# Will this change to a Trainium2 kernel pass its check?

The kernel runs 3 model parts in a row (gemma1b, dsv2, olmo1) on the 8 cores of one Trainium2 chip. It is written with Tile and Bass and kept as a source tree under src/, which a build step joins into one file. The check builds it, runs it in the instruction-level simulator with the race detector on, and compares the outputs with a reference. The source before the change passes.

## The change

~~~diff
--- a/src/common/consts.py
+++ b/src/common/consts.py
@@ -40,6 +40,7 @@
     k.m["consts"] = first.mark()
     for name, value in (("ones", 1.0), ("twos", 2.0), ("over512", 2.0**-9), ("over2048", 2.0**-11)):
         k.m[name] = k.pool.done(nc.gpsimd.memset(sb.tiny(name, [128, 128], BF)[:], value))
+    nc.gpsimd.memset(sb.tiny("minus_half", [128, 1], F32)[:], -0.5)
     k.m["eps"] = k.pool.done(nc.gpsimd.memset(sb.tiny("eps", [128, 1], F32)[:], 1e-6))
 def first_gain(k):
     k.g["g_a"] = k.sb.tiny("g_a", [128, 9], F32)[:]
--- a/src/dsv2/config.py
+++ b/src/dsv2/config.py
@@ -1,6 +1,7 @@
 TOKENS, D, FF = 256, 2048, 684
 YT = 9
 SCALE = 0.093819419
+EPS = 1e-6
 HIDDEN = [(128 * j, min(128, FF - 128 * j)) for j in range(6)]
 PAD = 128 * 6 - FF
 GROUPS = ((0, 48), (48, 80), (128, 128))
--- a/src/dsv2/inputs.py
+++ b/src/dsv2/inputs.py
@@ -27,9 +27,9 @@
     for rows in (slice(32, 64), slice(64, 128)):
         k.pool.wait(k.pool.last)
         k.m["d_down zeros"] = k.pool.done(k.nc.gpsimd.memset(k.sb["d_down"][rows, 5, :], 0.0))
-def load_down(k, after):
-    down, n = k.ins["dsv2_w_down"], HIDDEN[-1][1]
-    for j in range(5):
-        k.m.setdefault("d_down", []).append(k.stream.load(k.sb["d_down"][:, j : j + 1, :], tiles(down, j, j + 1), after))
-    k.m["d_down"].append(k.stream.load(k.sb["d_down"][0:n, 5, :], down[640:684, :], k.m["d_down zeros"]))
+def load_down(k, hidden, after):
+    for j in hidden:
+        rows = 128 if j < 5 else HIDDEN[5][1]
+        src = k.ins["dsv2_w_down"][128 * j : 128 * j + rows, :]
+        k.m.setdefault("d_down", []).append(k.stream.load(k.sb["d_down"][0:rows, j, :], src, [after, k.m["d_down zeros"]]))
 
--- a/src/dsv2/out.py
+++ b/src/dsv2/out.py
@@ -1,8 +1,8 @@
 import concourse.bass as bass
 from src.common.kit import ALU, F32, I32, X
 from src.common.norms import over_tokens, squares
-from src.common.ops import copy, mm, rsqrt, tt
-from src.dsv2.config import YT
+from src.common.ops import copy, mm, ts, tt
+from src.dsv2.config import EPS, YT
 def _cols(g):
     return slice(128 * g, 128 * g + 128)
 def w_o(k, g, bank):
@@ -39,8 +39,10 @@
     k.dve.wait(k.m["xg", g])
     parts = sb[f"xg{g}"].bitcast(F32)[:, :, 128:129].rearrange("p r c -> p c r")
     a = k.dve.done(k.nc.vector.tensor_reduce(out=total[:], in_=parts, axis=X, op=ALU.add))
-    k.act.wait(a, k.m["eps"])
-    a = rsqrt(k, scale[:], scale[:], total[:], 1.0 / 2048, sb["eps"][:])
+    k.dve.wait(a)
+    a = ts(k.dve, total[:], total[:], 1.0 / 2048, ALU.mult, EPS, ALU.add)
+    k.pool.wait(a, k.pool.last)
+    a = tt(k.pool, scale[:], total[:], sb["minus_half"][:], ALU.pow)
     k.pe.wait(a, k.m["ident_f"], k.banks.free[bank])
     t = mm(k, k.banks.acc(bank, 128, 128), scale[:].to_broadcast([128, 128]), sb["ident_f"][:], True, True, mark=True)
     k.dve.wait(t)
--- a/src/schedule.py
+++ b/src/schedule.py
@@ -146,35 +146,36 @@
         o_keys.turn_half(k, n // 2, n % 2, banks[n % 2], n % 2 == 1)
 def stream_for_mlp(k, part):
     if part == 0:
-        for k0 in (4, 8, 12):
-            d_inputs.load_up(k, "gate", k0, k0 + 4, k.m["yr", 0])
-        return
-    if part == 1:
-        for k0 in (0, 4, 8, 12):
-            d_inputs.load_up(k, "up", k0, k0 + 4, k.m["kvT", 1])
-        k.m["kT free"] = k.m["up done", 2]
-        return
-    d_inputs.load_down(k, k.m["xg", 0])
+        for k0 in (4, 8):
+            d_inputs.load_up(k, "gate", k0, k0 + 4, k.m["y", 0])
+    elif part == 1:
+        for name, k0 in (("gate", 12), ("up", 0), ("up", 4), ("up", 8), ("up", 12)):
+            d_inputs.load_up(k, name, k0, k0 + 4, k.m["kvT", 0])
+    elif part == 2:
+        d_inputs.load_down(k, range(3), k.m["d_mix", 0])
+    else:
+        d_inputs.load_down(k, (3, 4, 5), k.m["xg", 0])
 def dsv2_attention(k):
     project.latents(k, 0, 4)
     project.rotate_keys(k, 0, 3)
     queries(k, 0, (5, 6, 7))
     gemma1b_down(k, 2)
-    finish.rows(k, 0, (3, 4))
-    project.latents(k, 1, 4)
-    project.rotate_keys(k, 1, 3)
-    queries(k, 1, (5, 6, 7))
     stream_for_mlp(k, 1)
     lift_half(k, 0, (4, 5, 2, 3))
     d_attend.scores(k, 0, 0, 6)
     d_attend.scores(k, 0, 1, 7)
     d_attend.softmax(k, 0, (6, 7))
-    warm(k, 6, 0)
+    project.latents(k, 1, 4)
+    project.rotate_keys(k, 1, 3)
+    queries(k, 1, (5, 0, 1))
     d_attend.turn_probs(k, 0, 0, 2)
     d_attend.turn_probs(k, 0, 1, 3)
     d_attend.mix(k, 0, 0, 6)
     d_attend.mix(k, 0, 1, 7)
+    finish.rows(k, 0, (4, 5))
     lift_half(k, 1, (4, 5, 0, 1))
+    stream_for_mlp(k, 2)
+    k.m["kT free"] = k.m["up done", 2]
     for chunk, free in ((0, k.m["query", 1, 1]), (1, k.m["query", 1, 1]), (2, [k.m["kn", 1, 1], k.m["d_v", 1]])):
         o_inputs.load_keys(k, chunk, free)
     d_attend.scores(k, 1, 0, 4)
@@ -192,7 +193,7 @@
     d_out.send(k, 0, 2)
     turn_keys(k, (0, 1), 1, 2, 3)
     d_out.w_o(k, 1, 5)
-    stream_for_mlp(k, 2)
+    stream_for_mlp(k, 3)
     for chunk in (3, 4, 5):
         o_inputs.load_keys(k, chunk, k.m["d_out", 1] if chunk == 3 else k.m["keys read", chunk - 4])
     d_out.residual(k, 1, 5)
@@ -212,8 +213,8 @@
     def down(g, *quads, banks=(0, 1, 2, 3)):
         for n in quads:
             d_mlp.down(k, g, n // 2, n % 2, banks[n], n % 2 == 1)
+    act_tables.use(k, "silu")
     d_out.token_scales(k, 0, 5)
-    act_tables.use(k, "silu")
     for j in range(6):
         up(0, j)
     d_mlp.act(k, 0)
@@ -234,9 +235,9 @@
     o_inputs.load_wo(k, k.m["y1b", 0])
     up(1, 4)
     up(1, 5)
+    d_out.token_scales(k, 1, 4)
     d_mlp.act(k, 1)
     act_tables.use(k, "exp")
-    d_out.token_scales(k, 1, 4)
     up(2, 0)
     o_project.center(k, 4)
     down(1, 0, 1)
~~~

## Review

The diff moves weight loads and several steps in src/schedule.py, and the pool engine takes over the reciprocal root in src/dsv2/out.py. The hunks at lines 146 to 216 of src/schedule.py cover most of the reordering. Which steps and marks stand around stream_for_mlp and dsv2_attention, and which mark names does the old order use before the loads?

~~~text
$ cat -n src/schedule.py | sed -n '140,219p'
140	    lift.latent_scales(k, g, c)
141	    lift.values(k, g, d)
142	    lift.scale_keys(k, g, 0, a)
143	    lift.scale_keys(k, g, 1, b)
144	def turn_keys(k, banks, *halves):
145	    for n in halves:
146	        o_keys.turn_half(k, n // 2, n % 2, banks[n % 2], n % 2 == 1)
147	def stream_for_mlp(k, part):
148	    if part == 0:
149	        for k0 in (4, 8, 12):
150	            d_inputs.load_up(k, "gate", k0, k0 + 4, k.m["yr", 0])
151	        return
152	    if part == 1:
153	        for k0 in (0, 4, 8, 12):
154	            d_inputs.load_up(k, "up", k0, k0 + 4, k.m["kvT", 1])
155	        k.m["kT free"] = k.m["up done", 2]
156	        return
157	    d_inputs.load_down(k, k.m["xg", 0])
158	def dsv2_attention(k):
159	    project.latents(k, 0, 4)
160	    project.rotate_keys(k, 0, 3)
161	    queries(k, 0, (5, 6, 7))
162	    gemma1b_down(k, 2)
163	    finish.rows(k, 0, (3, 4))
164	    project.latents(k, 1, 4)
165	    project.rotate_keys(k, 1, 3)
166	    queries(k, 1, (5, 6, 7))
167	    stream_for_mlp(k, 1)
168	    lift_half(k, 0, (4, 5, 2, 3))
169	    d_attend.scores(k, 0, 0, 6)
170	    d_attend.scores(k, 0, 1, 7)
171	    d_attend.softmax(k, 0, (6, 7))
172	    warm(k, 6, 0)
173	    d_attend.turn_probs(k, 0, 0, 2)
174	    d_attend.turn_probs(k, 0, 1, 3)
175	    d_attend.mix(k, 0, 0, 6)
176	    d_attend.mix(k, 0, 1, 7)
177	    lift_half(k, 1, (4, 5, 0, 1))
178	    for chunk, free in ((0, k.m["query", 1, 1]), (1, k.m["query", 1, 1]), (2, [k.m["kn", 1, 1], k.m["d_v", 1]])):
179	        o_inputs.load_keys(k, chunk, free)
180	    d_attend.scores(k, 1, 0, 4)
181	    d_attend.scores(k, 1, 1, 5)
182	    d_attend.softmax(k, 1, (4, 5))
183	    finish.start(k, 2, 0)
184	    finish.end(k, 2, 1)
185	    d_attend.turn_probs(k, 1, 0, 2)
186	    d_attend.turn_probs(k, 1, 1, 3)
187	    d_attend.mix(k, 1, 0, 6)
188	    d_attend.mix(k, 1, 1, 7)
189	    d_out.w_o(k, 0, 4)
190	    d_out.residual(k, 0, 4)
191	    turn_keys(k, (0, 1), 0)
192	    d_out.send(k, 0, 2)
193	    turn_keys(k, (0, 1), 1, 2, 3)
194	    d_out.w_o(k, 1, 5)
195	    stream_for_mlp(k, 2)
196	    for chunk in (3, 4, 5):
197	        o_inputs.load_keys(k, chunk, k.m["d_out", 1] if chunk == 3 else k.m["keys read", chunk - 4])
198	    d_out.residual(k, 1, 5)
199	    turn_keys(k, (6, 7), 4)
200	    d_out.send(k, 1, 2)
201	    turn_keys(k, (6, 7), 5)
202	    finish.rows(k, 1, (2, 3))
203	    o_project.prepare(k)
204	    d_mlp.zero_rows(k)
205	def stream_for_olmo1(k):
206	    for i in range(3):
207	        for k0 in (0, 8):
208	            o_inputs.load_projection(k, i, k0, k0 + 8, ())
209	    o_inputs.load_values(k, 2, k.m["keys read", 2])
210	def dsv2_mlp_and_olmo1(k):
211	    up = lambda g, j: d_mlp.up_tile(k, g, j, UP[j % 2])
212	    def down(g, *quads, banks=(0, 1, 2, 3)):
213	        for n in quads:
214	            d_mlp.down(k, g, n // 2, n % 2, banks[n], n % 2 == 1)
215	    d_out.token_scales(k, 0, 5)
216	    act_tables.use(k, "silu")
217	    for j in range(6):
218	        up(0, j)
219	    d_mlp.act(k, 0)
~~~

Lines 147 to 157 of src/schedule.py show the old waits: "yr" 0 for gate, "kvT" 1 for up, "xg" 0 for d_down. The new ones are "y" 0, "kvT" 0, "d_mix" 0 and "xg" 0. The hazards are weights landing in bytes still read, and a mark read before it is set. From these names: where are d_down, gate, up and the marks set?

~~~text
$ grep -rnE 'd_down|d_gate|d_up\b|d_zeros|"y", |"yr"|"kvT"|"d_mix"|"kT free"|kT|up done' src
src/olmo1/plan.py:4:    row("B", 0, ("o_kT", [128, 96, 128], BF), ("o_w", [128, 16, 768], BF))
src/olmo1/attend.py:5:    k.pe.wait(k.m["o_q"], k.m["o_kT"], k.banks.free[bank] if first == 0 else None)
src/olmo1/attend.py:7:        k.m["o_S"] = mm(k, k.banks.acc(bank, 128, 1, pair), k.sb["o_kT"][:, pair, :], k.sb["o_q"][:, pair : pair + 1], True, True, mark=pair == last - 1)
src/olmo1/keys.py:10:    out, src = sb["o_kT"][:, pair : pair + 8, :].rearrange("p a s -> p (a s)"), k.banks.turn(bank, 128, 1024)
src/olmo1/keys.py:12:    lane.wait(t, k.m["kT free"])
src/olmo1/keys.py:14:    k.m.setdefault("o_kT", []).append(e)
src/gemma1b/inputs.py:23:def load_up(k, name, k0, k1, after=()):
src/gemma1b/inputs.py:26:def load_down(k, k0, k1, after=()):
src/gemma1b/mlp.py:26:    k.m["up done", g] = t
src/gemma1b/mlp.py:55:        k.m["y", g] = k.exchange.scatter(sb[f"y_dst{g}"][:], sb[f"y_src{g}"][:], "R p S k t -> S p R k t", after=[k.m["y part", g, i] for i in range(3)])
src/gemma1b/mlp.py:58:    k.pe.wait(k.m["y", g], k.banks.free[bank])
src/gemma1b/plan.py:12:             ("kT", [128, 2, 384], BF), ("qT", [128, 2, 192], BF), ("v", [128, 3, 256], BF), ("t1", [128, 2, 256], F32),
src/gemma1b/finish.py:25:    k.m["yr", g] = k.exchange.gather(sb[f"yr{g}"].bitcast(I32)[:].rearrange("p r a b -> p r (a b)"), src.bitcast(I32)[:].rearrange("p a b -> p (a b)"),
src/gemma1b/attend.py:7:    k.pe.wait(k.m["kT"], k.m["qT"][a], k.m["own"], k.banks.free[bank])
src/gemma1b/attend.py:11:        t = mm(k, s, sb["qT"][:, half, 128 * a : 128 * a + n], sb["kT"][:, half, :], False, half == 1, mark=half == 1)
src/schedule.py:26:        inputs.load_up(k, "w_gate", k0, k0 + 3)
src/schedule.py:58:    inputs.load_up(k, "w_up", 0, 3, k.pe.last)
src/schedule.py:59:    inputs.load_up(k, "w_up", 3, 6)
src/schedule.py:65:    inputs.load_up(k, "w_up", 6, 9, k.pe.last)
src/schedule.py:88:    inputs.load_down(k, 0, 3, k.m["hT", 0])
src/schedule.py:89:    inputs.load_down(k, 3, 7)
src/schedule.py:94:    d_inputs.load_up(k, "gate", 0, 4, done)
src/schedule.py:150:            d_inputs.load_up(k, "gate", k0, k0 + 4, k.m["yr", 0])
src/schedule.py:154:            d_inputs.load_up(k, "up", k0, k0 + 4, k.m["kvT", 1])
src/schedule.py:155:        k.m["kT free"] = k.m["up done", 2]
src/schedule.py:157:    d_inputs.load_down(k, k.m["xg", 0])
src/dsv2/inputs.py:18:def load_up(k, name, k0, k1, after):
src/dsv2/inputs.py:23:    for name in ("d_gate", "d_up"):
src/dsv2/inputs.py:29:        k.m["d_down zeros"] = k.pool.done(k.nc.gpsimd.memset(k.sb["d_down"][rows, 5, :], 0.0))
src/dsv2/inputs.py:30:def load_down(k, after):
src/dsv2/inputs.py:33:        k.m.setdefault("d_down", []).append(k.stream.load(k.sb["d_down"][:, j : j + 1, :], tiles(down, j, j + 1), after))
src/dsv2/inputs.py:34:    k.m["d_down"].append(k.stream.load(k.sb["d_down"][0:n, 5, :], down[640:684, :], k.m["d_down zeros"]))
src/dsv2/mlp.py:15:            k.m["d_zeros"] = k.pool.done(k.nc.gpsimd.memset(k.sb[f"d_hid{g}"][rows, 5, :], 0.0))
src/dsv2/mlp.py:18:    for w, bank, out in (("d_gate", banks[0], sb["d_a"]), ("d_up", banks[1], sb[f"d_hid{g}"])):
src/dsv2/mlp.py:20:        k.dve.wait(t, k.m["r2", half(g)[0]], k.m.get("d_a free"), k.m["d_zeros"])
src/dsv2/mlp.py:35:    k.pe.wait(k.m["d_down"], k.m["d_hid", g], k.banks.free[bank])
src/dsv2/mlp.py:39:            t = mm(k, y[:, s, :], sb["d_down"][:, j, 128 * m : 128 * m + 128], sb[f"d_hid{g}"][:, j, :], j == 0, j == 5, mark=j == 5)
src/dsv2/project.py:11:    k.pe.wait(k.m["yr", g], k.m["d_wkv"], k.banks.free[bank])
src/dsv2/project.py:16:    k.dve.wait(t, k.m["yr", g])
src/dsv2/project.py:19:    k.m["kvT", g] = k.exchange.gather(sb[f"kvT{g}"][:].rearrange("p (r t) -> p r t", r=8), sb[f"kv_src{g}"][:], "R p t -> S p R t", after=[e])
(51 lines in all)
~~~

Marks were shown: "y" at gemma1b/mlp.py line 55, "yr" at finish.py line 25, "kvT" at dsv2/project.py line 19; tile placements were cut off at 40 of 51 lines. The moved d_out.token_scales belongs to src/dsv2/out.py and d_mlp.act to src/dsv2/mlp.py, whose lines 15, 20 and 35 printed above. Which engine, tile and wait does act take around "r2", and who waits for d_down and its zeros?

~~~text
$ cat -n src/dsv2/mlp.py | sed -n '1,50p'
1	from src.common.kit import ACT, ALU
2	from src.common.ops import act_copy, activate, copy, mm, tt
3	from src.dsv2.config import FF, GROUPS, HIDDEN, half
4	def _product(k, g, j, w, bank):
5	    (_, n), (h, c0), h0 = GROUPS[g], half(g), HIDDEN[j][0]
6	    k.pe.wait(k.m["d_pad"], k.m[w], k.m["xg", h], k.banks.free[bank])
7	    for kt in range(16):
8	        t = mm(k, k.banks.acc(bank, 128, n), k.sb[w][:, FF * kt + h0 : FF * kt + h0 + 128], k.sb[f"xg{h}"][:, kt // 2, 128 * (kt % 2) + c0 : 128 * (kt % 2) + c0 + n],
9	               kt == 0, kt == 15, mark=kt == 15)
10	    return t
11	def zero_rows(k):
12	    for g in range(3):
13	        for rows in (slice(32, 64), slice(64, 128)):
14	            k.pool.wait(k.pool.last)
15	            k.m["d_zeros"] = k.pool.done(k.nc.gpsimd.memset(k.sb[f"d_hid{g}"][rows, 5, :], 0.0))
16	def up_tile(k, g, j, banks):
17	    sb, (c0, n), size = k.sb, GROUPS[g], HIDDEN[j][1]
18	    for w, bank, out in (("d_gate", banks[0], sb["d_a"]), ("d_up", banks[1], sb[f"d_hid{g}"])):
19	        t = _product(k, g, j, w, bank)
20	        k.dve.wait(t, k.m["r2", half(g)[0]], k.m.get("d_a free"), k.m["d_zeros"])
21	        k.m["d_ab", g] = k.banks.free[bank] = tt(k.dve, out[0:size, j, 0:n], k.banks.acc(bank, size, n), sb["r2"][0:size, c0 : c0 + n], ALU.mult)
22	def act(k, g):
23	    sb, n, size = k.sb, GROUPS[g][1], HIDDEN[-1][1]
24	    parts = ((slice(0, 128), slice(0, 5)), (slice(0, size), slice(5, 6)))
25	    k.act.wait(k.m["d_ab", g])
26	    for rows, tiles in parts:
27	        s = activate(k, sb["d_a"][rows, tiles, 0:n], sb["d_a"][rows, tiles, 0:n], ACT.Silu)
28	    k.dve.wait(s)
29	    for rows, tiles in parts:
30	        hid = sb[f"d_hid{g}"][rows, tiles, :]
31	        k.m["d_hid", g] = k.m["d_a free"] = tt(k.dve, hid, sb["d_a"][rows, tiles, 0:n], hid, ALU.mult)
32	def down(k, g, i, quad, bank, on_act):
33	    sb, n, src = k.sb, GROUPS[g][1], k.sb[f"d_y_src{g}"]
34	    y = k.banks.acc(bank, 128, 4 * n).rearrange("p (s t) -> p s t", s=4)
35	    k.pe.wait(k.m["d_down"], k.m["d_hid", g], k.banks.free[bank])
36	    for s in range(4):
37	        m = 2 * (4 * quad + s) + i
38	        for j in range(6):
39	            t = mm(k, y[:, s, :], sb["d_down"][:, j, 128 * m : 128 * m + 128], sb[f"d_hid{g}"][:, j, :], j == 0, j == 5, mark=j == 5)
40	    lane = k.act if on_act else k.dve
41	    lane.wait(t)
42	    out = src[:, 4 * quad : 4 * quad + 4, i, :]
43	    e = k.banks.free[bank] = act_copy(k, out, y) if on_act else copy(k.dve, out, y)
44	    k.m["d_y part", g, i, quad] = e
45	    if i and quad:
46	        parts = [k.m["d_y part", g, a, b] for a in (0, 1) for b in (0, 1)]
47	        k.m["d_y", g] = k.exchange.scatter(sb[f"d_y_dst{g}"][:], src[:], "R p S i t -> S p R i t", after=parts)
48	def finish(k, g, bank):
49	    sb, (c0, n) = k.sb, GROUPS[g]
50	    y = k.banks.acc(bank, 128, 2 * n)
~~~

In src/dsv2/mlp.py, act waits on the scalar engine for "d_ab" (line 25) and runs Silu (27); up_tile's DVE multiply waits for "r2" and "d_zeros" (20); down waits for "d_down" on PE (35), with no zeros mark. The memset of minus_half carries no done and is read after k.pool.wait(a, k.pool.last). What do wait, done and last record in the lane class?

~~~text
$ cat -n src/common/lanes.py | sed -n '1,60p'
1	class Mark:
2	    def __init__(self, sem, value):
3	        self.sem, self.value = sem, value
4	class Lane:
5	    def __init__(self, tc, eng, name):
6	        self.eng, self.name = eng, name
7	        self.sem = tc.alloc_semaphore(f"lane_{name}")
8	        self.count, self.seen = 0, {}
9	    def done(self, inst):
10	        inst.then_inc(self.sem, 1)
11	        self.count += 1
12	        self.last = Mark(self.sem, self.count)
13	        return self.last
14	    def wait(self, *marks):
15	        want = {}
16	        for m in flat(marks):
17	            if m.value > max(want.get(id(m.sem), (0,))[0], self.seen.get(id(m.sem), 0)):
18	                want[id(m.sem)] = (m.value, m.sem)
19	        for key, (value, sem) in want.items():
20	            self.eng.wait_ge(sem, value)
21	            self.seen[key] = value
22	def flat(marks):
23	    for m in marks:
24	        if m is None:
25	            continue
26	        if isinstance(m, (list, tuple)):
27	            yield from flat(m)
28	        else:
29	            yield m
~~~

Lines 9 to 21 of src/common/lanes.py show that done increments the lane semaphore and sets last, while wait issues wait_ge and skips values already seen; an unmarked memset adds no count. The diff's token_scales now waits a DVE value and pool.last. Which tiles does it touch, what follows the pool result, and where does "xg" originate in src/dsv2/out.py?

~~~text
$ cat -n src/dsv2/out.py | sed -n '6,56p'
6	def _cols(g):
7	    return slice(128 * g, 128 * g + 128)
8	def w_o(k, g, bank):
9	    sb = k.sb
10	    k.pe.wait(k.m["d_mix", g], k.m["loaded", "d_wo"], k.banks.free[bank])
11	    for m in (0, 1):
12	        for j in range(16):
13	            k.m["d_out", g] = mm(k, k.banks.acc(bank, 128, 128, 128 * m), sb["d_wo"][:, j, 128 * m : 128 * m + 128],
14	                                 sb[f"d_mix{g}"][:, j // 2, j % 2, :], j == 0, j == 15, mark=j == 15)
15	def residual(k, g, bank):
16	    sb, dve = k.sb, k.dve
17	    shape = lambda a: a.rearrange("p (r o t) -> p r o t", r=8, o=1)
18	    dve.wait(k.m["d_out", g], k.m["gains"])
19	    for m in (0, 1):
20	        x = sb[f"yr{g}"][:, :, bass.ds((k.dve_pid * 2 + m) % YT, 1), :]
21	        a = tt(dve, shape(sb["x2"][:, m, _cols(g)]), shape(k.banks.acc(bank, 128, 128, 128 * m)), x, ALU.add)
22	    k.banks.free[bank] = k.m["x2", g] = a
23	    dve.wait(a)
24	    e = tt(dve, sb["xg_src"][:, g, 0:256].rearrange("p (m t) -> p m t", m=2), sb["x2"][:, :, _cols(g)], over_tokens(k.g["d_m"], 128), ALU.mult)
25	    k.m["xg_src", g] = e
26	    k.m["x2_sq", g] = squares(k, sb["x2"][:, :, _cols(g)], a, sb["x2_sq"][:, :, _cols(g)])
27	def send(k, g, bank):
28	    sb = k.sb
29	    k.pe.wait(k.m["x2_sq", g], k.m["ones"], k.banks.free[bank])
30	    for m in (0, 1):
31	        t = mm(k, k.banks.acc(bank, 128, 1), sb["x2_sq"][:, m, _cols(g)], sb["ones"][:, 0:1], m == 0, m == 1, mark=m == 1)
32	    k.dve.wait(t)
33	    a = k.banks.free[bank] = copy(k.dve, sb["xg_src"].bitcast(F32)[:, g, 128:129], k.banks.acc(bank, 128, 1))
34	    before = [k.m["y0b", 2]] if g else []
35	    k.m["xg", g] = k.exchange.gather(sb[f"xg{g}"].bitcast(I32)[:], sb["xg_src"].bitcast(I32)[:, g, :], "R p c -> S p R c", after=[a, k.m["xg_src", g], *before])
36	def token_scales(k, g, bank):
37	    sb = k.sb
38	    total, scale = sb.tiny(f"x2_total{g}", [128, 1], F32), sb.tiny(f"x2_scale{g}", [128, 1], F32)
39	    k.dve.wait(k.m["xg", g])
40	    parts = sb[f"xg{g}"].bitcast(F32)[:, :, 128:129].rearrange("p r c -> p c r")
41	    a = k.dve.done(k.nc.vector.tensor_reduce(out=total[:], in_=parts, axis=X, op=ALU.add))
42	    k.act.wait(a, k.m["eps"])
43	    a = rsqrt(k, scale[:], scale[:], total[:], 1.0 / 2048, sb["eps"][:])
44	    k.pe.wait(a, k.m["ident_f"], k.banks.free[bank])
45	    t = mm(k, k.banks.acc(bank, 128, 128), scale[:].to_broadcast([128, 128]), sb["ident_f"][:], True, True, mark=True)
46	    k.dve.wait(t)
47	    k.m["r2", g] = k.banks.free[bank] = copy(k.dve, sb["r2"][:, _cols(g)], k.banks.acc(bank, 128, 128))
~~~

src/dsv2/out.py lines 8 to 47 show w_o waiting for "d_mix", "xg" gathered with "y0b" 2 for g=1, and the old scale made by rsqrt on act. The race on d_down, gate, up bytes and the size of the tiny area remain open. From sb.tiny in the diff and row( in olmo1/plan.py: where does each tile lie?

~~~text
$ grep -rnE '\brow\(|^ +\("|def (tiny|row|load|rows|load_down|load_up|warm)\b' src
src/olmo1/plan.py:4:    row("B", 0, ("o_kT", [128, 96, 128], BF), ("o_w", [128, 16, 768], BF))
src/olmo1/plan.py:5:    row("B", 24576 + 8192, ("y2_all", [48, 8, 256], BF))
src/olmo1/plan.py:6:    row("C", 0, ("o_keys", [128, 4, 16, 128], BF))
src/olmo1/plan.py:7:    at = row("C", 0, ("o_v0", [128, 64, 128], BF), ("y1T", [128, 8, 2, 48], BF), ("o_c", [128, 16, 48], BF), ("o_sq", [128, 16, 48], BF),
src/olmo1/plan.py:8:             ("o_mix", [128, 8, 2, 48], BF))
src/olmo1/plan.py:10:    row("D", 36864, ("o_v1", [128, 16, 128], BF))
src/olmo1/plan.py:11:    at = row("D", 46272, ("o_v2", [128, 16, 128], BF), ("o_wo", [128, 16, 256], BF))
src/olmo1/plan.py:13:    at = row("D", 40960, ("o_e", [96, 128], F32), ("o_p", [96, 128], BF), ("o_pT", [128, 96], BF), ("o_qk", [128, 4, 48], BF),
src/olmo1/plan.py:14:             ("o_vT", [128, 96], F32), ("o_q", [128, 96], BF), ("o_qxk", [128, 96], F32))
src/olmo1/plan.py:16:    row("D", 25600, ("o_cg", [128, 16, 48], BF))
src/olmo1/plan.py:17:    row("D", 31232, ("o_s", [128, 96], F32))
src/olmo1/out.py:12:def rows(k, bank):
src/main.py:30:    nc.sync.dma_start(out=outs[1][0:128, :], in_=row("y1_all0"))
src/main.py:31:    nc.sync.dma_start(out=outs[2][:, :], in_=row("y2_all"))
src/main.py:32:    nc.sync.dma_start(out=outs[1][128:256, :], in_=row("y1_all1"))
src/gemma1b/inputs.py:23:def load_up(k, name, k0, k1, after=()):
src/gemma1b/inputs.py:26:def load_down(k, k0, k1, after=()):
src/gemma1b/plan.py:6:    row("A", 0, ("x_tok", [128, 3, 1152], BF), ("xT", [128, 9, 384], BF), ("w_k", [128, 9, 256], BF), ("w_v", [128, 9, 256], BF),
src/gemma1b/plan.py:7:        ("w_q", [128, 9, 256], BF), ("w_o", [128, 8, 1152], BF))
src/gemma1b/plan.py:8:    row("B", 0, ("w_gate", [128, KT * FF + PAD], BF), ("w_up", [128, KT * FF + PAD], BF), ("w_down", [128, 7, 1152], BF))
src/gemma1b/plan.py:9:    row("C", 22656, ("junk", [128, 3, 1152], BF), ("x48", [48, 1152], BF))
src/gemma1b/plan.py:10:    at = row("D", 0, ("mask", [128, 2, 384], BF), ("cos", [128, 3, 128], BF), ("sin", [128, 3, 128], BF), ("head_gains", [1, 512], BF),
src/gemma1b/plan.py:11:             ("ck", [128, 3, 256], F32), ("sk", [128, 3, 256], F32), ("cq", [128, 2, 256], F32), ("sq", [128, 2, 256], F32),
src/gemma1b/plan.py:12:             ("kT", [128, 2, 384], BF), ("qT", [128, 2, 192], BF), ("v", [128, 3, 256], BF), ("t1", [128, 2, 256], F32),
src/gemma1b/plan.py:13:             ("t2", [128, 2, 256], F32), ("kr", [128, 2, 256], BF), ("prob", [128, 2, 384], F32), ("probn", [128, 2, 384], BF),
src/gemma1b/plan.py:14:             ("probT", [128, 3, 192], BF))
src/gemma1b/plan.py:15:    at = row("D", at, ("mix_src", [128, 8, 2, 24], BF), ("mix", [128, 8, 2, 24], BF), ("cos_q", [128, 2, 128], BF), ("sin_q", [128, 2, 128], BF))
src/gemma1b/plan.py:17:    at = row("D", 32768, ("xo", [128, KT, OWN], BF), ("x1", [128, KT, OWN], F32))
src/gemma1b/plan.py:19:        at = row("D", at, (f"nsq{slot}", [128, KT, EACH], BF), (f"yg{slot}", [128, KT, EACH], F32), (f"x1g{slot}", [128, KT, EACH], F32))
src/gemma1b/plan.py:21:        at = row("D", at, (f"h_src{g}", [128, KT, EACH], BF), (f"yr_src{g}", [128, KT + 2, EACH], BF))
src/gemma1b/plan.py:22:    at = row("D", at, ("y0_tok", [16, 1152], BF))
src/gemma1b/plan.py:25:        row("D", BLOCK * g, (f"hT{g}", [128, 8, KT, EACH], BF), (f"hid{g}", [128, 7, 128], BF), (f"y_src{g}", [128, 8, KT, EACH], BF),
src/gemma1b/plan.py:27:    row("D", BLOCK * 2 + 2304 + 1792, ("gate2", [128, 7, 128], BF))
src/gemma1b/plan.py:28:    row("D", BLOCK * GROUPS, ("act1", [128, 2, 128], BF))
src/gemma1b/finish.py:27:def rows(k, g, banks):
src/common/warm.py:2:def warm(k, n, bank):
src/common/arena.py:20:    def tiny(self, name, shape, dtype):
src/common/arena.py:27:    def row(self, zone, at, *items):
src/common/stream.py:8:    def load(self, out, in_, after=()):
src/common/consts.py:27:    def load(self, out, in_):
(65 lines in all)
~~~

The lines printed show byte offsets by zone for gemma1b and olmo1 and tiny and row at src/common/arena.py lines 20 and 27; the dsv2 rows were cut off at 40 lines, and no release of a slot was printed. The plans found are named plan.py, so the dsv2 one likely sits beside config.py. At which zone and byte do d_gate, d_up and d_down lie, and beside whom?

~~~text
$ cat -n src/dsv2/plan.py | sed -n '1,50p'
1	from src.common.kit import BF, F32
2	from src.dsv2.config import FF, GROUPS, PAD
3	def place(k):
4	    row = k.sb.row
5	    row("C", 0, ("d_wq", [128, 9, 384], BF), ("d_wkv", [128, 9, 192], BF), ("d_lift", [128, 4, 512], BF), ("d_wo", [128, 16, 256], BF),
6	        ("d_down", [128, 6, 2048], BF))
7	    row("C", 27264, ("d_wq_raw", [128, 16, 384], BF), ("d_wkv_raw", [128, 16, 192], BF))
8	    row("A", 0, ("d_gate", [128, 16 * FF + PAD], BF), ("d_up", [128, 16 * FF + PAD], BF))
9	    at = row("D", 43712, *((f"yr{h}", [128, 8, 11, 16], BF) for h in (0, 1)),
10	             *((f"kvT{h}", [128, 512], BF) for h in (0, 1)), *((f"kv_src{h}", [128, 64], BF) for h in (0, 1)),
11	             *((f"k_raw{h}", [128, 128], BF) for h in (0, 1)))
12	    at = row("D", at, ("qn", [128, 2, 256], BF), ("q_raw", [128, 256], BF), ("q_rot", [128, 256], BF), ("d_t1", [128, 128], F32),
13	        ("d_t2", [128, 128], F32), ("d_cosT", [128, 256], BF), ("d_sinT", [128, 256], BF), ("d_mix_src", [128, 2, 128], BF),
14	        ("k_rot", [128, 256], BF), ("kn", [128, 2, 256], BF), ("fold", [128, 384], F32))
15	    assert k.sb.at["fold"] == 58304 and at <= 60096
16	    row("D", 60096, ("x2", [128, 2, 256], F32))
17	    row("D", 0, ("lat_sq0", [128, 4, 128], BF), ("lat_r0", [128, 128], F32), ("d_prob0", [128, 2, 128], F32), ("d_probn0", [128, 2, 128], BF),
18	        ("d_probT0", [128, 2, 128], BF), ("d_v", [128, 2, 256], BF), ("d_mix0", [128, 8, 2, 128], BF))
19	    row("D", 8704, ("lat_sq1", [128, 4, 128], BF), ("lat_r1", [128, 128], F32), ("d_probn1", [128, 2, 256], BF), ("d_probT1", [128, 2, 256], BF))
20	    row("D", 13312, ("d_mix1", [128, 8, 2, 128], BF))
21	    row("D", 17408, ("xg1", [128, 8, 258], BF), ("d_prob1", [128, 2, 256], F32))
22	    row("D", 27136, ("xg0", [128, 8, 258], BF), ("xg_src", [128, 2, 258], BF))
23	    row("D", 12288, ("x2_sq", [128, 2, 256], BF))
24	    row("D", 0, ("r2", [128, 256], F32), ("d_a", [128, 6, 128], BF))
25	    row("D", 3584, ("y1_tok", [128, 2, 256], BF), *((f"d_hid{g}", [128, 6, n], BF) for g, (_, n) in enumerate(GROUPS)), ("y1b", [128, 2, 256], BF))
26	    row("D", 8704, *((f"d_y_src{g}", [128, 8, 2, n], BF) for g, (_, n) in enumerate(GROUPS)))
27	    for g, place_ in enumerate((58560, 43712, 32768)):
28	        row("D", place_, (f"d_y_dst{g}", [128, 8, 2, GROUPS[g][1]], BF))
29	    row("B", 24576, ("y1_all0", [128, 8, 256], BF), ("y1_all1", [128, 8, 256], BF))
~~~

src/dsv2/plan.py lines 5 and 6 give d_down C 22656 to 47232 (6912+3456+4096+8192 before it; 24576 long), over d_wq_raw and d_wkv_raw at C 27264 (line 7); gate and up take A over gemma1b's attention tiles. The diff's earlier loads need the last readers of those bytes done. In which order do gemma1b's steps, the pads, d_down zeros and "y" 0 come in src/schedule.py?

~~~text
$ cat -n src/schedule.py | sed -n '60,139p'
60	    qkv.turn_rotated(k, "k", 2, 0)
61	    qkv.rotate(k, "q", 1, 0)
62	    qkv.turn_rotated(k, "q", 0, 1)
63	    qkv.values(k, 1)
64	    qkv.project(k, "v", 2)
65	    inputs.load_up(k, "w_up", 6, 9, k.pe.last)
66	    attend.scores(k, 0, 2)
67	    qkv.turn_rotated(k, "q", 1, 0)
68	    attend.scores(k, 1, 3)
69	    attend.softmax(k, (2, 3))
70	    qkv.values(k, 2)
71	    turn_x.own_x(k, 6)
72	    attend.turn_probs(k, 0, 4)
73	    attend.turn_probs(k, 1, 5)
74	    attend.mix(k, 7)
75	def gemma1b_out(k):
76	    consts.turn_gains(k, 6)
77	    fold.turn_tables(k, 7)
78	    warm(k, 8, 5)
79	    d_inputs.load_kv(k, [k.m["mix"], k.m["kr", "q", 1], k.m["xo"]])
80	    d_inputs.load_tiles(k, "w_q", 0, 4)
81	    out.w_o(k, 0)
82	    for g in range(3):
83	        warm(k, 4, 5)
84	        out.residual(k, g, (1, 6, 7)[g], 0)
85	    act_tables.use(k, "gelu")
86	def stream_for_dsv2(k):
87	    done = [k.m["x1", 2], k.m["y_attn"]]
88	    inputs.load_down(k, 0, 3, k.m["hT", 0])
89	    inputs.load_down(k, 3, 7)
90	    d_inputs.load_tiles(k, "w_q", 4, 16)
91	    d_inputs.load_tiles(k, "w_lift", 0, 4)
92	    d_inputs.load_tiles(k, "w_o", 0, 16)
93	    d_inputs.pad(k, done)
94	    d_inputs.load_up(k, "gate", 0, 4, done)
95	UP = ((0, 2), (1, 3))
96	def gemma1b_down(k, g, banks=(0, 1, 2)):
97	    for c in range(3):
98	        mlp.down_part(k, g, c, banks[c], c == 1)
99	def gemma1b_mlp(k):
100	    up = lambda g, j: mlp.up_tile(k, g, j, UP[j % 2])
101	    late = lambda j: mlp.late_tile(k, 2, j, UP[j % 2])
102	    for j in range(7):
103	        up(0, j)
104	        for i in {1: (0, 1), 2: (2, 3), 3: (4, 5), 4: (6, 7), 5: (8,)}.get(j, ()):
105	            fold.fold_tile(k, "wkv", i)
106	    for j in range(7):
107	        up(1, j)
108	        if j > 3:
109	            fold.fold_tile(k, "wq", j - 4)
110	    act_tables.use(k, "exp")
111	    for n, bank in enumerate((4, 5, 6, 7, 4, 5)):
112	        mlp.down_part(k, n // 3, n % 3, bank, n % 3 == 1)
113	        fold.fold_tile(k, "wq", n + 3)
114	    late(0), late(1)
115	    fold.fold_lift(k)
116	    d_inputs.zero_down(k, k.m["folded"])
117	    late(2)
118	    finish.start(k, 0, 7)
119	    late(3)
120	    finish.end(k, 0, 4)
121	    late(4)
122	    finish.send(k, 0, 5)
123	    finish.start(k, 1, 6)
124	    late(5)
125	    finish.end(k, 1, 7)
126	    late(6)
127	    finish.send(k, 1, 4)
128	    act_tables.use(k, "gelu")
129	    mlp.late_act(k, 2)
130	    act_tables.use(k, "exp")
131	def queries(k, g, banks):
132	    for part, bank in zip((2, 0, 1), banks):
133	        project.query_tile(k, g, part, bank)
134	    project.rotate_queries(k, g, banks[0])
135	def lift_half(k, g, banks):
136	    a, b, c, d = banks
137	    lift.latent_squares(k, g)
138	    lift.keys(k, g, 0, a)
139	    lift.keys(k, g, 1, b)
~~~

Line 87 makes "x1" 2 and "y_attn" the condition for the first gate load; zero_down follows "folded" (116), and the "y" 0 producer mlp.down_part is called at 112. Moved finish.rows(k, 0) now runs after d_attend.mix(0), whose d_mix0 lies in D 0 to 8704. Which tiles does rows read in gemma1b/finish.py?

~~~text
$ cat -n src/gemma1b/finish.py | sed -n '1,50p'
1	from src.common.kit import ALU, F32, I32
2	from src.common.norms import squares, token_scale
3	from src.common.ops import act_copy, tt, turn
4	from src.gemma1b.config import EACH, KT
5	from src.gemma1b.mlp import total
6	from src.gemma1b.out import norm_end, norm_start, own
7	def start(k, g, bank):
8	    y, ready = total(k, g, bank)
9	    k.banks.free[bank] = norm_start(k, g, y, ready, k.g["g_m2"])
10	def y0_of(k, g):
11	    return k.sb[f"yr_src{g}"][:, 0:9, :]
12	def end(k, g, bank):
13	    sb, y = k.sb, y0_of(k, g)
14	    a = norm_end(k, g, bank)
15	    k.dve.wait(a)
16	    k.m["y0b", g] = k.m["norm free", g % 2] = tt(k.dve, y, sb[f"yg{g % 2}"][:], sb["x1"][:, :, own(g)], ALU.add)
17	    if g < 2:
18	        k.m["y0 sq", g] = squares(k, y, k.m["y0b", g], sb[f"nsq{g % 2}"][:])
19	def send(k, g, bank):
20	    sb, src = k.sb, k.sb[f"yr_src{g}"]
21	    ones = [sb["twos"][:] if kt < 7 else sb["ones"][:] for kt in range(KT)]
22	    ready = [k.m["y0 sq", g], k.m["twos"]]
23	    scale = src.bitcast(F32)[:].rearrange("p a b -> p (a b)")[:, 72:88]
24	    a = k.m["norm free", g % 2] = token_scale(k, sb[f"nsq{g % 2}"][:], ready, scale, 2048, bank, ones)
25	    k.m["yr", g] = k.exchange.gather(sb[f"yr{g}"].bitcast(I32)[:].rearrange("p r a b -> p r (a b)"), src.bitcast(I32)[:].rearrange("p a b -> p (a b)"),
26	                                      "R p f -> S p R f", after=[a, k.m["y0b", g]])
27	def rows(k, g, banks):
28	    sb, done, before = k.sb, [], k.m.get("y0 read")
29	    k.pe.wait(k.m["y0b", g])
30	    for b, k0, k1 in ((banks[0], 0, 5), (banks[1], 5, 9)):
31	        k.pe.wait(k.banks.free[b])
32	        for kt in range(k0, k1):
33	            t = turn(k, k.banks.turn(b, EACH, 128, 128 * (kt - k0)), y0_of(k, g)[:, kt, :], k.c["ident"], mark=kt == k1 - 1)
34	        k.act.wait(t, before)
35	        e = k.banks.free[b] = act_copy(k, sb["y0_tok"][:, 128 * k0 : 128 * k1], k.banks.turn(b, EACH, 128 * (k1 - k0)))
36	        done.append(e)
37	    k.m["y0_rows", g] = k.exchange.gather(k.out_rows[g][:, :, :], sb["y0_tok"][:], "R p f -> S R p f", after=done)
38	    k.m["y0 read"] = k.m["y0_rows", g].read
~~~

rows reads yr_src through y0_of, waits "y0b" and "y0 read" (lines 28 to 38); dsv2's D rows that precede the MLP sit in 0 to 32296 or from 43712, and what overwrites yr_src was left open. From the diff, ALU.pow and the unmarked memset of minus_half remain. What do the docs say of pow on gpsimd and of one semaphore covering earlier instructions of its engine?

~~~text
$ grep -rnE '\bpow\b|in program order|in order|completion order|earlier instruction|same engine|same queue' docs
(library or docs, not printed)
~~~

The docs, memories/02-psum.md line 210, call the GpSimdE queue strict FIFO, so a later marked pool memset likely covers minus_half; the docs printed nothing on pow. From k.stream.load, tiny, ts and tt in the diff: which semaphores, waits and size limits do these helpers in src/common use?

~~~text
$ grep -rnE 'then_inc|dma_start\(|alloc_|assert|def (tiny|ts|tt|load|gather|row)\b|tensor_tensor\(|tensor_scalar\(|self\.(sems|turn|count|n|i|lanes|queue|low|end|top)\b|lane\.wait|Mark\(' src/common
src/common/finished.py:3:        self.k, self.sem = k, k.tc.alloc_semaphore("finished")
src/common/finished.py:4:        self.lanes = (k.pe, k.act, k.dve, k.pool, k.sp)
src/common/finished.py:7:        sem = self.landed[name] = self.k.tc.alloc_semaphore(f"landed_{name}")
src/common/finished.py:8:        lane.wait(arrival)
src/common/finished.py:9:        lane.eng.nop().then_inc(sem, 1)
src/common/finished.py:11:        for lane in self.lanes:
src/common/finished.py:12:            lane.eng.nop().then_inc(self.sem, 1)
src/common/finished.py:17:        return {(self.landed[n], 1): [t[:]] for n, t in outputs.items()} | {(self.sem, len(self.lanes)): rest}
src/common/arena.py:10:        nc.alloc_sbuf_tensor("arena", [128, sum(size for _, size in ZONES.values()) // 2], mybir.dt.bfloat16)
src/common/arena.py:16:        assert at % 32 == 0 and at + size <= room, (name, zone, at, size, room)
src/common/arena.py:18:        self.tensors[name] = self.nc.alloc_sbuf_tensor_at(name, list(shape), dtype, offset=BASE + start + at)
src/common/arena.py:20:    def tiny(self, name, shape, dtype):
src/common/arena.py:27:    def row(self, zone, at, *items):
src/common/banks.py:4:        self.f32 = [nc.alloc_psum_tensor(f"bank{b}", [128, 512], mybir.dt.float32) for b in range(8)]
src/common/stream.py:6:        self.k, self.depth, self.count = k, depth, 0
src/common/stream.py:7:        self.ring = [k.tc.alloc_semaphore(f"stream{i}") for i in range(depth)]
src/common/stream.py:8:    def load(self, out, in_, after=()):
src/common/stream.py:11:        turn, slot = divmod(self.count, self.depth)
src/common/stream.py:12:        self.count += 1
src/common/stream.py:14:            sp.wait(Mark(self.ring[slot], 16 * turn))
src/common/stream.py:15:        sp.eng.dma_start(out=out, in_=in_).then_inc(self.ring[slot], 16)
src/common/stream.py:16:        return Mark(self.ring[slot], 16 * (turn + 1))
src/common/lanes.py:7:        self.sem = tc.alloc_semaphore(f"lane_{name}")
src/common/lanes.py:8:        self.count, self.seen = 0, {}
src/common/lanes.py:10:        inst.then_inc(self.sem, 1)
src/common/lanes.py:11:        self.count += 1
src/common/lanes.py:12:        self.last = Mark(self.sem, self.count)
src/common/consts.py:26:        self.lane, self.sem, self.count = lane, k.tc.alloc_semaphore(name), 0
src/common/consts.py:27:    def load(self, out, in_):
src/common/consts.py:28:        self.lane.eng.dma_start(out=out, in_=in_).then_inc(self.sem, 16)
src/common/consts.py:29:        self.count += 16
src/common/consts.py:31:        return Mark(self.sem, self.count)
src/common/ops.py:13:def tt(lane, out, a, b, op):
src/common/ops.py:14:    return lane.done(lane.eng.tensor_tensor(out=out, in0=a, in1=b, op=op))
src/common/ops.py:15:def ts(lane, out, a, s1, op0, s2=None, op1=None):
src/common/ops.py:17:        return lane.done(lane.eng.tensor_scalar(out=out, in0=a, scalar1=s1, scalar2=None, op0=op0))
src/common/ops.py:18:    return lane.done(lane.eng.tensor_scalar(out=out, in0=a, scalar1=s1, scalar2=s2, op0=op0, op1=op1))
src/common/ops.py:20:    return lane.done(lane.eng.scalar_tensor_tensor(out=out, in0=a, scalar=s, in1=b, op0=op0, op1=op1))
src/common/exchange.py:12:        arrived, read = self.k.tc.alloc_semaphore(f"arrived{n}"), self.k.tc.alloc_semaphore(f"read{n}")
src/common/exchange.py:14:        mark = Mark(arrived, trigger.ins.remote_sem_inc())
(42 lines in all)
~~~

stream.py lines 11 to 16 make sp wait for a ring slot's earlier load before reuse, and exchange.py line 12 allocates one semaphore pair per exchange; arena.py line 16 checks a room, though tiny's own limit stayed unprinted. From ops.py line 14, tensor_tensor with ALU.pow runs on gpsimd. Does lib list pow as an ALU operation, and with any engine restriction?

~~~text
$ grep -rnE '\bpow\b' lib/concourse
(library or docs, not printed)
~~~

The lib lines show pow listed in alu_op_type.py line 57, and numerics/gpsimd.py lines 55 and 99 describe it for the Pool engine through tensor_tensor, the form the diff uses. Taken as closed: pow, minus_half order, ring slots, marks set first. Open: tiny's limit, the attention tiles in project.py and the exchange's remote writes. Does the changed kernel pass the check?

## Verdict

1. The change moves the reciprocal root from ACT to DVE plus Pool, loads several weight parts earlier, and moves latents, queries and finish.rows.
2. minus_half: its memset has no mark. token_scales waits pool.last; zero_rows (mlp.py 11-15), called at schedule.py 204 before token_scales at 215, leaves later marked memsets. The docs call the GpSimdE queue strict FIFO, so their count likely covers minus_half. lanes.py 14-21 skips a value that an equal or higher wait on the same semaphore covers. pow is a Pool operation in lib.
3. r2: PE waits for the Pool mark, DVE for PE (out.py 44-47), and up_tile waits for "r2" (mlp.py 20). act waits for "d_ab" (25).
4. gate and up lie in A over gemma1b's attention tiles. The first gate load waits for "x1" 2 and "y_attn" (schedule.py 87, 94), and sp issues later loads behind it; "y" 0 and "kvT" 0 exist by then.
5. d_down, C 22656 to 47232, covers the raw weights; zero_down takes "folded" (116), and every new d_down load waits for the zeros and for "d_mix" 0 or "xg" 0.
6. A ring slot is waited for before reuse (stream.py 11-16), so completion order cannot confuse counts.
7. Marks are set before their waits, so a cycle is unlikely. The heaviest risk, minus_half, is taken as closed. Open but light: tiny's room, project.py and attend.py tiles, yr_src's overwriter, remote writes; the old order already ran latents and queries 1 before scores 0, which closes nothing. Likely passes.

Forecast: passes.

## The check

~~~text
tile_stack_gemma1b_dsv2_olmo1.py: 42 modules, 1596 lines
Relative error of output 0 in the simulator: 4.993e-03
Relative error of output 1 in the simulator: 6.619e-03
Relative error of output 2 in the simulator: 7.564e-03
1 passed
~~~

## What the pass rests on

The changed kernel passed with relative errors of 4.993e-03, 6.619e-03 and 7.564e-03, so the expected result held. One order that the change adds is k.pool.wait(a, k.pool.last) in token_scales, which puts the Pool power after the DVE write of x2_total. Which engine issues exchange.gather and waits its after marks, and could that order Pool behind DVE anyway?

~~~text
$ cat -n src/common/exchange.py | sed -n '1,40p'
1	from concourse import mybir
2	from src.common.lanes import Mark
3	F32 = mybir.dt.float32
4	class Exchange:
5	    def __init__(self, k):
6	        self.k, self.sends = k, 0
7	        self.all_read = []
8	    def _send(self, after, out, in_, **word):
9	        pool = self.k.pool
10	        pool.wait(after)
11	        n, self.sends = self.sends, self.sends + 1
12	        arrived, read = self.k.tc.alloc_semaphore(f"arrived{n}"), self.k.tc.alloc_semaphore(f"read{n}")
13	        trigger = pool.eng.remote_dma_broadcast_einops(out, in_, remote_sem=arrived, local_sem=read, **word)
14	        mark = Mark(arrived, trigger.ins.remote_sem_inc())
15	        mark.read = Mark(read, pool.eng.remote_dma_broadcast_local_sem_inc)
16	        mark.ready = after
17	        self.all_read.append(mark.read)
18	        return mark
19	    def prime(self):
20	        sb = self.k.sb
21	        if "prime_src" not in sb.tensors:
22	            self.k.m["prime_src"] = self.k.pool.done(self.k.nc.gpsimd.memset(sb.tiny("prime_src", [128, 2], F32)[:], 0.0))
23	        landing = sb.tiny(f"prime{self.sends}", [128, 8, 2], F32)
24	        self.all_read.append(self.gather(landing[:], sb["prime_src"][:], "R p c -> S p R c", after=[self.k.m["prime_src"]]))
25	    def gather(self, out, in_, word, after=()):
26	        return self._send(after, out, in_, repeat=word)
27	    def scatter(self, out, in_, word, after=()):
28	        return self._send(after, out, in_, rearrange=word)
~~~

The tile x2_total comes from sb.tiny in token_scales. How does tiny in src/common/arena.py place and limit a tensor, so that a read before the DVE write would meet bytes with or without an earlier writer?

~~~text
$ cat -n src/common/arena.py | sed -n '1,36p'
1	from concourse import mybir
2	BASE = 16512
3	ZONES = {"CONST": (0, 8192), "A": (8192, 46080), "B": (54272, 49152), "C": (103424, 47232), "D": (150656, 62176)}
4	SIZE = {mybir.dt.bfloat16: 2, mybir.dt.float32: 4}
5	class Arena:
6	    def __init__(self, nc):
7	        self.nc, self.tensors, self.tiny_at = nc, {}, ZONES["CONST"][0]
8	        self.at = {}
9	        self.used = set()
10	        nc.alloc_sbuf_tensor("arena", [128, sum(size for _, size in ZONES.values()) // 2], mybir.dt.bfloat16)
11	    def put(self, name, shape, dtype, zone, at):
12	        size = SIZE[dtype]
13	        for n in shape[1:]:
14	            size *= n
15	        start, room = ZONES[zone]
16	        assert at % 32 == 0 and at + size <= room, (name, zone, at, size, room)
17	        self.at[name] = at
18	        self.tensors[name] = self.nc.alloc_sbuf_tensor_at(name, list(shape), dtype, offset=BASE + start + at)
19	        return self.tensors[name]
20	    def tiny(self, name, shape, dtype):
21	        size = SIZE[dtype]
22	        for n in shape[1:]:
23	            size *= n
24	        at, self.tiny_at = self.tiny_at, self.tiny_at + (size + 31) // 32 * 32
25	        self.used.add(name)
26	        return self.put(name, shape, dtype, "CONST", at)
27	    def row(self, zone, at, *items):
28	        for name, shape, dtype in items:
29	            size = SIZE[dtype]
30	            for n in shape[1:]:
31	                size *= n
32	            self.put(name, shape, dtype, zone, at)
33	            at += (size + 31) // 32 * 32
34	        return at
35	    def __getitem__(self, name):
36	        self.used.add(name)
~~~

Exchange lines 8 to 13 show that _send waits on Pool and triggers there, so Pool is ordered behind the marks that the sends before token_scales wait for. Arena lines 11 to 26 give each tiny its own bytes in CONST, rounded to 32, with the room checked. Does the kernel fail at x2_total once Pool no longer waits for the DVE result?

The mark a in k.pool.wait(a, k.pool.last) orders the Pool power, which reads x2_total, after the DVE tensor_scalar that writes it. The sends before token_scales wait for earlier marks, so they do not order Pool behind this write, and tiny gives x2_total its own bytes. With a removed and pool.last kept, Pool may read x2_total0 before DVE has written it, or at least with no order. The kernel should stop at that read, likely with an uninitialized read if Pool arrives first, otherwise with RaceCondition.

~~~diff
--- a/src/dsv2/out.py
+++ b/src/dsv2/out.py
@@ -41,7 +41,7 @@
     a = k.dve.done(k.nc.vector.tensor_reduce(out=total[:], in_=parts, axis=X, op=ALU.add))
     k.dve.wait(a)
     a = ts(k.dve, total[:], total[:], 1.0 / 2048, ALU.mult, EPS, ALU.add)
-    k.pool.wait(a, k.pool.last)
+    k.pool.wait(k.pool.last)
     a = tt(k.pool, scale[:], total[:], sb["minus_half"][:], ALU.pow)
     k.pe.wait(a, k.m["ident_f"], k.banks.free[bank])
     t = mm(k, k.banks.acc(bank, 128, 128), scale[:].to_broadcast([128, 128]), sb["ident_f"][:], True, True, mark=True)
~~~

The check should fail in the simulator at the Pool power of token_scales on x2_total0, likely with an uninitialized read because Pool runs ahead of DVE, and otherwise with RaceCondition between DVE and Pool.

~~~text
tile_stack_gemma1b_dsv2_olmo1.py: 42 modules, 1596 lines
E   concourse.bass_interp.WorkerFailure: Worker process crashed during simulation: 2 (exit code 1), 3 (exit code 1), 4 (exit code 1), 5 (exit code 1), 6 (exit code 1), 7 (exit code 1), 8 (exit code 1)
E   Worker 2 raised RuntimeError: Attempt to read data for sbuf tensor timed_kernel/x2_total0_2574 (id: 184) accessed memory that's uninitialized [len(self.mem_ids) = 194]
E   caused by RuntimeError: in instruction I-2581: OpDebugInfo(OpDebugInfoData { op_name: None, tensorizer_id: None, filename: Some("tile_stack_gemma1b_dsv2_olmo1.py"), lineno: Some(292), bass_funcname: Some("common_ops__tt"), kernel_name: Some("test_tile_stack_gemma1b_dsv2_olmo1:timed_kernel"), 
E   (The other workers' errors are in this exception's `raised`, and on stderr.)
1 failed
~~~

## Why

In token_scales of src/dsv2/out.py, DVE writes x2_total and Pool then raises it to the power minus one half. The mark a in k.pool.wait(a, k.pool.last) puts the Pool read after the last DVE write. The changed kernel passed; with a alone removed, worker 2 stopped on an uninitialized read of x2_total0, in an instruction issued through tt in src/common/ops.py. These runs bear out that one wait. They do not isolate pool.last, which stands before the read of minus_half, nor the moved weight loads, the ring slots in src/common/stream.py or the moved finish.rows.

The kernel held where the engine reading x2_total for the root, ACT before the change and Pool after it, waited for the mark of the last DVE write, and failed where Pool lacked that wait.

Read before the verdict: src/schedule.py:140-219, src/dsv2/mlp.py:1-50, src/common/lanes.py:1-60, src/dsv2/out.py:6-56, src/dsv2/plan.py:1-50, src/schedule.py:60-139, src/gemma1b/finish.py:1-50.
